# Will this change to a Trainium2 kernel pass its check?

The kernel runs 4 model parts in a row (falcon, t5enc, olmo, t5dec) on the 8 cores of one Trainium2 chip. It is written with Tile and Bass and kept as a source tree under src/, which a build step joins into one file. The check builds it, runs it in the instruction-level simulator with the race detector on, and compares the outputs with a reference. The source before the change passes.

## The change

~~~diff
--- a/src/falcon/down.py
+++ b/src/falcon/down.py
@@ -5,62 +5,48 @@
 from src.common.planner import Later, act_us, dve_us, mm_us
 from src.common.routes import ALL_ENGINES, NEAR_ENGINES, lanes_to_rank0, to_distance
 from src.falcon.config import DC, KF, NS
-def _down_order(s):
-    if s < NS - 1:
-        return [(i, 0, DC) for i in (1, 2, 3, 0)]
-    others = lambda lo, n: [(i, lo, n) for i in (1, 2, 3)]
-    own = [(0, lo, P) for lo in range(0, DC, P)]
-    return [*others(0, 256), own[0], *others(256, 128), *others(384, 128), *own[1:]]
 def plan_down(k, s):
-    rest = k.tile(f"rest{s}", [P, DC], F32, key="rest", plus=s * 2 * KB)
+    rest = k.rest[s] = k.tile(f"rest{s}", [P, DC], F32, key="rest", plus=s * 2 * KB)
     sum_base = lambda: k.nc.vector.tensor_tensor(rest[:], k.x2[s][:], k.b_down[:], ALU.add)
-    base = k.op(f"down{s}.base", {"dve": (0.6, k.scoped(f"down{s}", sum_base))}, [k.hid_ready[s][0]], 50 + s)
-    got, done = {c: base for c in range(0, DC, P)}, []
-    for n, (i, lo, width) in enumerate(_down_order(s)):
-        bank, cut, columns = ("acc", "s0", "acc", "s1")[n % 4], slice(lo, lo + width), range(lo, lo + width, P)
-        if s == NS - 1 and not i:
-            bank = "pv" if lo < 2 * P else "acc"
-        so_far = {got[c] for c in columns}
-        if i:
-            got.update(dict.fromkeys(columns, _plan_other(k, s, i, cut, bank, rest, so_far)))
-        else:
-            done.append((lo, width, _plan_own(k, s, cut, bank, rest, so_far)))
-    return done
-def _matmuls(k, s, i, cut, acc, f0, count):
-    pairs = ((k.hid[s][:, f, :], k.w_down[i][f // 4][:, f % 4, cut]) for f in range(f0, f0 + count))
-    return accumulate(k.nc, acc.opened()[:, : cut.stop - cut.start], pairs, start=f0 == 0, stop=f0 + count == KF)
-def _plan_own(k, s, cut, bank, rest, so_far):
-    name, width = f"down{s}.0.{cut.start}", cut.stop - cut.start
+    got = k.op(f"down{s}.base", {"dve": (0.6, k.scoped(f"down{s}", sum_base))}, [k.hid_ready[s][0]], 50 + s)
+    for i, bank in ((1, "acc"), (2, "s0"), (3, "acc")):
+        k.summed, k.sent = _plan_other(k, s, i, bank)
+        if s < NS - 1:
+            add = k.scoped(f"down{s}", lambda i=i: _add(k, s, i, rest[:]))
+            got = k.op(f"down{s}.{i}.add", {"dve": (dve_us(DC), add)}, [k.sent, got], 50 + s)
+    return _plan_own(k, s, got)
+def _add(k, s, i, out):
+    return k.nc.vector.tensor_tensor(out, k.rest[s][:], k.recv[s][:, i - 1, :], ALU.add)
+def _matmuls(k, s, i, acc, f0, count):
+    pairs = ((k.hid[s][:, f, :], k.w_down[i][f // 4][:, f % 4, :]) for f in range(f0, f0 + count))
+    return accumulate(k.nc, acc.opened()[:], pairs, start=f0 == 0, stop=f0 + count == KF)
+def _plan_own(k, s, got):
+    tag, bank = f"down{s}", "s1"
     acc = Later(lambda: k.tagged(bank, (P, DC), name="down"))
     steps = []
     for f0 in range(0, KF, 4):
         needs = [k.hid_ready[s][f0 // 4], k.ready_down[0][f0 // 4]]
-        steps.append((f0, mm_us(width, 4), lambda f0=f0: _matmuls(k, s, 0, cut, acc, f0, 4), needs))
-    first, prev = k.chain(name, f"down{s}", bank, steps, 50 + s)
-    final = lambda: k.nc.vector.tensor_tensor(k.final[s][:, cut], acc[:, :width], rest[:, cut], ALU.add)
-    cost = 0.1 + dve_us(width)
-    return k.op(f"{name}.final", {"dve": (cost, k.scoped(f"down{s}", final))}, [prev, *so_far], 5, closes=[first])
-def _plan_other(k, s, i, cut, bank, rest, so_far):
-    tag, lo, width = f"down{s}", cut.start, cut.stop - cut.start
+        steps.append((f0, mm_us(DC, 4), lambda f0=f0: _matmuls(k, s, 0, acc, f0, 4), needs))
+    first, prev = k.chain(f"{tag}.0", tag, bank, steps, 50 + s)
+    out = (k.final[s] if s < NS - 1 else k.rest[s])[:]
+    final = lambda: k.nc.vector.tensor_tensor(out, acc[:], k.rest[s][:], ALU.add)
+    return k.op(f"{tag}.final", {"dve": (0.1 + dve_us(DC), k.scoped(tag, final))}, [prev, got], 5, closes=[first])
+def _plan_other(k, s, i, bank):
+    tag = f"down{s}"
     acc = Later(lambda: k.tagged(bank, (P, DC), name="down"))
-    part = k.tile(f"part{s}_{i}_{lo}", [P, width], key="part", plus=((3 * s + i - 1) * DC + lo) * 2)
+    part = k.tile(f"part{s}_{i}", [P, DC], key="part", plus=(3 * s + i - 1) * DC * 2)
     def section():
         acc.open()
         done = {("act", 1): [part, acc[:]], ("pe", 1): [k.hid[s], *k.w_down[i]]}
         with k.relay.section(f"{tag}_{i}", done) as relay:
-            relay.step("pe", _matmuls(k, s, i, cut, acc, 0, KF))
+            relay.step("pe", _matmuls(k, s, i, acc, 0, KF))
             relay.wait(k.nc.scalar, "pe", 1)
-            relay.step("act", k.nc.scalar.copy(part[:], acc[:, :width]))
+            relay.step("act", k.nc.scalar.copy(part[:], acc[:]))
     deps = [*k.hid_ready[s], *k.ready_down[i]]
-    pe = k.op(f"{tag}.{i}.{lo}", {"pe": (mm_us(width, KF), k.scoped(tag, section))}, deps, 50 + s, opens=bank)
-    copied = k.op(f"{tag}.{i}.{lo}.copy", {"act": (act_us(width), lambda: None)}, [pe], 9, closes=[pe])
-    k.summed, k.sent = pe, _to_distance(k, s, i, cut, part, copied)
-    add = lambda: k.nc.vector.tensor_tensor(rest[:, cut], rest[:, cut], k.recv[s][:, i - 1, cut], ALU.add)
-    return k.op(f"{tag}.{i}.{lo}.add", {"dve": (dve_us(width), k.scoped(tag, add))}, [k.sent, *so_far], 50 + s)
-def _to_distance(k, s, i, cut, part, copied):
-    name, engines = f"part{s}_{i}_{cut.start}", ALL_ENGINES if i == 1 else NEAR_ENGINES
-    dst = k.recv[s][:, i - 1, cut]
-    return k.exchange(name, to_distance(name, engines, i, part[:], dst), "down", [dst], [copied], 8, 3.0)
+    pe = k.op(f"{tag}.{i}", {"pe": (mm_us(DC, KF), k.scoped(tag, section))}, deps, 50 + s, opens=bank)
+    copied = k.op(f"{tag}.{i}.copy", {"act": (act_us(DC), lambda: None)}, [pe], 9, closes=[pe])
+    name, engines, dst = f"part{s}_{i}", ALL_ENGINES if i == 1 else NEAR_ENGINES, k.recv[s][:, i - 1, :]
+    return pe, k.exchange(name, to_distance(name, engines, i, part[:], dst), "down", [dst], [copied], 8, 3.0)
 def plan_rows_to_all(k, s, ready, summed, sent):
     nc, tag = k.nc, f"rows{s}"
     turned = Later(lambda: k.tagged("st", (P, DC // P, P), BF16, name="rows_t"))
@@ -84,28 +70,29 @@
     q = k.op(f"{tag}.squares", {"act": (act_us(DC), k.scoped(tag, squares))}, [ready], 8)
     o = k.op(f"{tag}.out", {"dve": (0.7, k.scoped(tag, out))}, [t, q], 5, closes=[t])
     a = k.send(tag, send, [o, sent], 5, 12.0)
-    places = {0: k.final[s][:].unsqueeze(1), **{r: t[:] for r, t in k.natural[s].items()}}
-    _to_rank0(k, s, slice(0, DC), [ready, a], places)
-def _to_rank0(k, s, cut, deps, places):
-    name, width = f"natural{s}.{cut.start}", cut.stop - cut.start
-    runs = sorted(places)
-    def place(rank):
-        first = max(r for r in runs if r <= rank)
-        return places[first][:, rank - first, cut]
-    def send():
-        sets, piece = {name: range(1, 8)}, (k.final[s][:, cut], place)
-        to_rank0(k.ex, sets, [piece], own=False, lanes=lanes_to_rank0(small=width <= P), group="rows")
+    b = k.send(f"gather{s}", lambda: _send_rows(k, s), [ready, a], 5, 4.0)
+    k.op(f"store{s}", {"sp": (0.5, k.scoped(f"store{s}", lambda: _store_rows(k, s)))}, [b], 60)
+def _place(k, s, rank):
+    first = max(r for r in k.natural[s] if r <= rank)
+    return k.natural[s][first][:, rank - first, :]
+def _send_rows(k, s):
+    pieces = [(k.final[s][:], lambda rank: _place(k, s, rank))]
+    to_rank0(k.ex, {f"natural{s}": range(1, 8)}, pieces, own=False, lanes=lanes_to_rank0(small=False), group="rows")
+def _store_rows(k, s):
     pairs = []
-    for first in runs:
-        end = first + places[first].shape[1]
+    for first, places in {**k.natural[s], 0: k.final[s][:].unsqueeze(1)}.items():
+        end = first + places.shape[1]
         for lo, hi in ((first, min(end, 4)), (max(first, 4), end)):
             if lo < hi:
                 rows = slice((2 * s + lo // 4) * P, (2 * s + lo // 4 + 1) * P)
                 dst = k.prog.outs[0][rows, :].rearrange("p (c n) -> p c n", n=DC)
-                pairs.append((dst[:, lo % 4 : lo % 4 + hi - lo, cut], places[first][:, lo - first : hi - first, cut]))
-    arrived = k.send(f"gather{s}.{cut.start}", send, deps, 5, 4.0)
-    emit = k.scoped(f"store{s}", lambda: store_rows(k.tc, pairs))
-    k.op(f"store{s}.{cut.start}", {"sp": (0.5, emit)}, [arrived], 60)
-def plan_last_rows(k, s, lo, width, ready):
-    _to_rank0(k, s, slice(lo, lo + width), [ready], {0: k.rows[:]})
+                pairs.append((dst[:, lo % 4 : lo % 4 + hi - lo, :], places[:, lo - first : hi - first, :]))
+    store_rows(k.tc, pairs)
+def last_rows(k):
+    s = NS - 1
+    for i in (1, 2, 3):
+        _add(k, s, i, (k.final[s] if i == 3 else k.rest[s])[:])
+    _send_rows(k, s)
+    _store_rows(k, s)
+    k.ex.settle_all()
 
--- a/src/falcon/plan.py
+++ b/src/falcon/plan.py
@@ -11,7 +11,7 @@
     x=92, xn=100, h=108, w_qkv=124, v=148, ka=153, qa=161, pt=169, mix=181, junk=182,
     w_up2=92, w_up3=108,
     w_down1=124, w_down2=140, recv=156, part=168, rest=181,
-    nat0=81, nat1=116, nat2=76, nat2_6=123, nat2_7=180,
+    nat0=81, nat1=116, nat2=76, nat2_6=123, nat2_7=180, nat3=56, final3=63,
 )
 BANKS = dict(acc=(0, 1), s0=(2,), s1=(3,), st=(4,), pv=(6, 7))
 def plan():
--- a/src/falcon/stages.py
+++ b/src/falcon/stages.py
@@ -3,7 +3,7 @@
 from src.common.planner import Planned
 from src.falcon.attention import plan_attention, plan_exchange_mix
 from src.falcon.config import DC, NB, NS
-from src.falcon.down import plan_down, plan_last_rows, plan_rows_to_all
+from src.falcon.down import plan_down, plan_rows_to_all
 from src.falcon.mlp import plan_load_w_down, plan_load_w_up, plan_up
 from src.falcon.oproj import plan_ln2, plan_loads_o, plan_o_proj
 from src.falcon.plan import BANKS, plan
@@ -48,32 +48,29 @@
     k.planner.run()
     k.ex.settle_all()
 def down_and_rows(k, guest, landing_sums):
-    k.rows = k.tile("rows3", [P, 8, DC], key="rows", plus=3 * 8 * KB)
     k.final = [k.tile(f"final{s}", [P, DC], key="mix_src", plus=s * KB) for s in range(NS - 1)]
-    k.final.append(k.rows[:, 0, :])
+    k.final.append(k.tile(f"final{NS - 1}", [P, DC]))
     k.turned = [k.tile(f"turned{s}", [P, DC]) for s in range(NS - 1)]
     k.sums = [k.tile(f"sums{s}", [P, 1], F32) for s in range(NS - 1)]
     k.sum_cols, k.sum_rows = ([k.tile(f"sum_{name}{s}", [P, 32]) for s in range(NS - 1)] for name in ("cols", "rows"))
     for cols in k.sum_cols:
         k.nc.gpsimd.memset(cols[:], 0.0)
-    k.landing_sums = landing_sums()
+    k.landing_sums, k.rest = landing_sums(), {}
     k.xT = [k.tile(f"xT{s}", [P, 8, DC], key="rows", plus=s * 8 * KB) for s in range(NS - 1)]
-    counts = ((("nat0", 1, 7),), (("nat1", 1, 7),), (("nat2", 1, 5), ("nat2_6", 6, 1), ("nat2_7", 7, 1)))
-    k.natural = [{first: k.tile(name, [P, n, DC]) for name, first, n in slot} for slot in counts]
+    places = {"nat0": (0, 1, 7), "nat1": (1, 1, 7), "nat2": (2, 1, 5), "nat2_6": (2, 6, 1), "nat2_7": (2, 7, 1), "nat3": (3, 1, 7)}
+    k.natural = [{} for _ in range(NS)]
+    for name, (s, first, n) in places.items():
+        k.natural[s][first] = k.tile(name, [P, n, DC])
     k.recv = [k.tile(f"recv{s}", [P, 3, DC], key="recv", plus=s * 3 * KB) for s in range(NS)]
-    k.ex.open(33, [*k.recv, k.rows, *k.xT, *k.landing_sums, *(t for slot in k.natural for t in slot.values())])
-    behind_slot = guest(k, k.up_read[NS - 1][3])
-    done = {}
+    k.ex.open(24, [*k.recv, *k.xT, *k.landing_sums, *(t for slot in k.natural for t in slot.values())])
+    behind_slot, ready = guest(k, k.up_read[NS - 1][3]), {}
     for s in range(NS):
-        for lo, width, done[s] in plan_down(k, s):
-            if s < NS - 1:
-                behind_slot(s, done[s])
-            else:
-                plan_last_rows(k, s, lo, width, done[s])
+        ready[s] = plan_down(k, s)
+        if s < NS - 1:
+            behind_slot(s, ready[s])
         if s:
-            plan_rows_to_all(k, s - 1, done[s - 1], k.summed, k.sent)
+            plan_rows_to_all(k, s - 1, ready[s - 1], k.summed, k.sent)
     k.planner.run()
-    k.ex.settle_all()
     tiles = (k.xT[i // 2][:, block(i % 2, 4), :] for i in range(6))
     k.prog.next_x = NextX([t.rearrange("p c (b t) -> p (c b) t", t=P) for t in tiles], sums=k.landing_sums)
 
--- a/src/schedule.py
+++ b/src/schedule.py
@@ -1,5 +1,6 @@
 from functools import partial
 from src.common.program import program
+from src.falcon import down as falcon_down
 from src.falcon import stages as falcon
 from src.olmo import stages as olmo
 from src.t5dec import stages as t5dec
@@ -8,7 +9,7 @@
 STAGES = (
     ("falcon", falcon.up_to_hidden),
     ("falcon", falcon.down_and_rows, ("t5enc", t5enc.plan_early), ("t5enc", t5enc.landing_sums)),
-    ("t5enc", t5enc.start),
+    ("t5enc", t5enc.start, ("falcon", falcon_down.last_rows)),
     ("t5enc", t5enc.attention),
     ("t5enc", t5enc.hidden, ("olmo", olmo.load_half), ("t5dec", t5dec.load_source)),
     ("olmo", olmo.early),
--- a/src/t5enc/plan.py
+++ b/src/t5enc/plan.py
@@ -69,7 +69,7 @@
     return gain
 def weight(e, which, k, cols):
     return e.w_k[k // 8][:, k % 8, cols] if which == "w_k" else {"w_q": e.w_q, "w_v": e.w_v}[which][:, k, cols]
-def rest_loads(e):
+def load_bias(e):
     ins = e.ins
     strip = lambda h: bass.AP(ins["pos_bias"], h * NB, [[1, P], [1, STRIP]])
     loads = e.filled_parts("strip", HEADS, [P, STRIP], strip, "strips")
@@ -77,6 +77,8 @@
     e.g_m = e.tile("g_m", [P, 2])
     with e.nc.allow_non_contiguous_dma(reason="256 gains, 2 per partition"):
         e.stream.load([*loads, Load(e.g_m, ins["g_m"][:].rearrange("(m p) -> p m", p=P))])
+def rest_loads(e):
+    ins = e.ins
     rows = ins["w_o"][:, :].rearrange("(r p j) n -> p r j n", p=P, j=2)
     loads = [e.filled("w_o", [P, KD, CW], rows, lambda t: t[:].rearrange("p (r j) n -> p r j n", j=2))]
     halves = lambda key, k, n, name: e.filled_parts(
--- a/src/t5enc/stages.py
+++ b/src/t5enc/stages.py
@@ -9,7 +9,7 @@
 from src.t5enc.ffn import down, ffn_unit, ffn_up, send_hid, send_out, store_out
 from src.t5enc.oproj import ffn_columns, ffn_row, ffn_row_on_pool, ffn_stats, project_o, send_xy
 from src.t5enc.plan import (
-    RINGS, attention_tiles, early_tiles, ffn_tiles, plan, plan_first_loads, rest_loads, start_tiles,
+    RINGS, attention_tiles, early_tiles, ffn_tiles, load_bias, plan, plan_first_loads, rest_loads, start_tiles,
 )
 from src.t5enc.qkv import project_qk, project_v, row_broadcast, row_stats
 class Encoder(Layer):
@@ -39,12 +39,14 @@
     e.const.make("ones")
     nc.gpsimd.memset(e.ssq[3][:], 0.0)
     zero_one(nc, e.flip[:], [([[1, P]], 1 - P, 1)])
-def start(e):
+def start(e, last_rows):
     e.nc.scalar.preload_act_table_set("natural_log_exp_and_others")
     e.ring = e.banks(RINGS["start"])
     start_tiles(e)
+    load_bias(e)
+    run(START, start_steps(e))
+    last_rows()
     rest_loads(e)
-    run(START, start_steps(e))
     for i in range(NT):
         own_blocks(e.nc.gpsimd, e.xres[:, :, block(i)], e.xT[i], e.prog.pid(e.nc.gpsimd))
 def attention(e):
~~~

## Review

The diff adds the places nat3=56 and final3=63 in src/falcon/plan.py and keeps nat3, final3, recv3 and rest3 in use into t5enc.start. This look asks how src/falcon/plan.py turns these numbers into bytes, and which other falcon tiles have a place near 56 to 64.

~~~text
$ cat -n src/falcon/plan.py | sed -n '1,60p'
1	from src.common.arena import X_AT, Plan
2	from src.common.config import KB
3	SBUF = dict(
4	    w_up0=0, w_up1=16,
5	    x_late=0,
6	    h_in=16,
7	    w_o=32, mix_in=48,
8	    h2=64,
9	    x2=80,
10	    mix_src=88,
11	    x=92, xn=100, h=108, w_qkv=124, v=148, ka=153, qa=161, pt=169, mix=181, junk=182,
12	    w_up2=92, w_up3=108,
13	    w_down1=124, w_down2=140, recv=156, part=168, rest=181,
14	    nat0=81, nat1=116, nat2=76, nat2_6=123, nat2_7=180,
15	)
16	BANKS = dict(acc=(0, 1), s0=(2,), s1=(3,), st=(4,), pv=(6, 7))
17	def plan():
18	    fixed = {name: at * KB for name, at in SBUF.items()}
19	    return Plan({**fixed, "rows": X_AT["t5enc"]}, [(189 * KB, 204 * KB), (91 * KB, 92 * KB)])
~~~

Lines 3 to 19 of src/falcon/plan.py give kilobyte offsets: recv at 156, rest at 181, mix_in at 48, h2 at 64; the diff adds nat3 at 56 and final3 at 63. They do not show the t5enc places. The diff splits load_bias off rest_loads in src/t5enc/plan.py, so this look asks which bytes the start tiles and those loads take.

~~~text
$ cat -n src/t5enc/plan.py | sed -n '1,80p'
1	from concourse import bass
2	from src.common.arena import X_AT, Plan
3	from src.common.config import ALU, BF16, CW, D, F32, KB, KD, P, block
4	from src.common.planner import Later, dve_us
5	from src.common.stream import Load, by_blocks
6	from src.t5enc.config import (
7	    DH, FC, HEADS, NB, NF, NT, N_HID, N_NEXT, N_PB, N_PT, N_SEND, N_SN, N_XY, SSQ_GROUPS, STRIP, T,
8	)
9	SBUF = dict(
10	    w_g=0,
11	    strips=20,
12	    w_u=56,
13	    w_o=76, qt=84, kt=87,
14	    w_k=92, w_q=100, w_v=108,
15	    w_d=164,
16	)
17	MIX = 92 * KB
18	HID = (116 * KB, 126 * KB, 92 * KB, 102 * KB)
19	XYRAW = 136 * KB
20	SSQ = 189 * KB + 1344
21	SN = X_AT["olmo"]
22	PB = SN + N_SN * T * 4
23	PT = PB + N_PB * T * 2
24	BANKS = dict(pt=(0, 1), o=2, s=(4, 6))
25	RINGS = dict(start=(5, 2, 4, 3, 0, 1, 6, 7), attention=(3,), hand_over=(4, 5, 6, 7, 3), ffn=range(8))
26	def plan():
27	    fixed = {name: at * KB for name, at in SBUF.items()}
28	    for i in range(6):
29	        fixed |= {f"xy{i}": X_AT["t5enc"] + 4 * KB * i, f"mix{i}": MIX + 4 * KB * i, f"rows{i}": SN + 4 * KB * i}
30	        fixed[f"hid_all{i}"] = HID[i % N_HID]
31	    fixed |= {f"sn{n}": SN + T * 4 * n for n in range(N_SN)}
32	    fixed |= {f"pb{n}": PB + T * 2 * n for n in range(N_PB)}
33	    fixed |= {f"pt{n}": PT + T * 2 * n for n in range(N_PT)}
34	    fixed["xyraw"] = XYRAW
35	    at = 20 * KB
36	    for names, size in (
37	        (("gu0", "gu1", "gu2"), 4 * P), (("gl0", "gl1", "gl2"), 2 * P), (("rb2_0", "rb2_1"), 4 * P),
38	        (("hid0", "hid1", "hid2"), 10 * P), (("sst0", "sst1"), 512),
39	        ([f"outp{n}" for n in range(NT)], 2 * CW),
40	    ):
41	        for name in names:
42	            fixed[name], at = at, at + size
43	    fixed |= {"g_a": 204 * KB, "g_rows": 205 * KB - 256 - 128, "own": X_AT["olmo own"]}
44	    fixed |= {f"ssq_in{n}": SSQ + 512 * n for n in range(3)}
45	    rest = [(204 * KB + 32, 204 * KB + 896 - 256), (184 * KB, 189 * KB), (90 * KB, 92 * KB)]
46	    return Plan(fixed, [(189 * KB, SSQ), (SSQ + 2 * KB, 204 * KB), *rest], BANKS)
47	def plan_first_loads(e, host, after):
48	    nc, rows = e.nc, e.tile("g_rows", [KD, P])
49	    halves = e.filled_parts("w_k", 2, [P, 8, CW], lambda n: by_blocks(e.ins["w_k"][block(n, D // 2), :]), "w_k")
50	    w_q, w_v = (e.filled(name, [P, KD, CW], by_blocks(e.ins[name])) for name in ("w_q", "w_v"))
51	    e.w_k, e.w_q, e.w_v, e.g_a = [one.tile for one in halves], w_q.tile, w_v.tile, e.tile("g_a", [P, KD])
52	    emit = lambda: e.stream.soft(rows[:], e.ins["g_a"][:].rearrange("(k p) -> k p", p=P))
53	    loaded = host.op("t5enc.g_rows", {"pool": (1.0, emit)}, [after], 54, lag=16.0)
54	    turned = Later(lambda: host.tagged("st", (P, KD), BF16, name="gains_t"))
55	    turn = lambda: nc.tensor.transpose(turned.open()[:], rows[:], e.const.ident[0:KD, 0:KD])
56	    t = host.op("t5enc.turn_gains", {"pe": (0.1, turn)}, [loaded], 49, opens="st")
57	    copy = lambda: nc.vector.tensor_copy(e.g_a[:], turned[:])
58	    gains = host.op("t5enc.gains", {"dve": (0.1, copy)}, [t], 5, closes=[t])
59	    def gained(w, k, lo, n):
60	        by = e.g_a[:, k : k + n].unsqueeze(2).broadcast_to([P, n, CW])
61	        return lambda: nc.vector.tensor_tensor(w[:, lo : lo + n, :], w[:, lo : lo + n, :], by, ALU.mult)
62	    weights = ((("w_k", 0.5, halves[0], 0), ("w_k", 0.5, halves[1], 8)), (("w_q", 1.0, w_q, 0), ("w_v", 1.0, w_v, 0)))
63	    ready = {(n, k): host.load(f"t5enc.{n}{k}", size, [one], [after], prio=55) for n, size, one, k in sum(weights, ())}
64	    def gain(slot, behind):
65	        for n, _, one, k in weights[slot - 1] if slot else ():
66	            for lo in range(0, one.tile.shape[1], 2):
67	                ways = {"dve": (dve_us(2 * CW), gained(one.tile, k + lo, lo, 2))}
68	                host.op(f"t5enc.{n}{k + lo}.gained", ways, [ready[n, k], gains, behind], 95)
69	    return gain
70	def weight(e, which, k, cols):
71	    return e.w_k[k // 8][:, k % 8, cols] if which == "w_k" else {"w_q": e.w_q, "w_v": e.w_v}[which][:, k, cols]
72	def rest_loads(e):
73	    ins = e.ins
74	    strip = lambda h: bass.AP(ins["pos_bias"], h * NB, [[1, P], [1, STRIP]])
75	    loads = e.filled_parts("strip", HEADS, [P, STRIP], strip, "strips")
76	    e.bias = [one.tile for one in loads]
77	    e.g_m = e.tile("g_m", [P, 2])
78	    with e.nc.allow_non_contiguous_dma(reason="256 gains, 2 per partition"):
79	        e.stream.load([*loads, Load(e.g_m, ins["g_m"][:].rearrange("(m p) -> p m", p=P))])
80	    rows = ins["w_o"][:, :].rearrange("(r p j) n -> p r j n", p=P, j=2)
~~~

Lines 11, 12, 15 and 45 answer it in part: w_u begins at 56, w_d at 164, strips at 20, and the unplaced t5enc tiles may use 184 to 189, while diff and falcon plan put rest3 at 181+6=187 with DC floats per row. Lines 47 to 80 do not list start_tiles. This look asks what start_tiles and rest_loads place, and in what order.

~~~text
$ cat -n src/t5enc/plan.py | sed -n '80,150p'
80	    rows = ins["w_o"][:, :].rearrange("(r p j) n -> p r j n", p=P, j=2)
81	    loads = [e.filled("w_o", [P, KD, CW], rows, lambda t: t[:].rearrange("p (r j) n -> p r j n", j=2))]
82	    halves = lambda key, k, n, name: e.filled_parts(
83	        key, 2, [P, k, n], lambda half: by_blocks(ins[name][block(half, k * P), :]), key
84	    )
85	    w_g, w_u, w_d = halves("w_g", 8, FC, "w_gate"), halves("w_u", 8, FC, "w_up"), halves("w_d", 4 * NF, CW, "w_down")
86	    e.stream.load([*loads, w_g[0], w_u[0], w_g[1], w_u[1], *w_d])
87	    e.w_o = loads[0].tile
88	    e.w_g, e.w_u, e.w_d = ([one.tile for one in w] for w in (w_g, w_u, w_d))
89	def early_tiles(e):
90	    t = lambda name, shape, dtype=BF16: e.tile(name, [P, *shape], dtype)
91	    e.v, e.ssqcol, e.colf = t("v", [NT, HEADS, DH + 1]), e.tiles("ssqcol", 2, [P, 32]), t("colf", [32], F32)
92	    e.ssq.append(t("ssq_in3", [8 * 32 * len(SSQ_GROUPS[3])]))
93	    e.flip = t("flip", [P])
94	def start_tiles(e):
95	    t = lambda name, shape, dtype=BF16: e.tile(name, [P, *shape], dtype)
96	    e.xT, e.sums = e.prog.next_x.rows, e.prog.next_x.sums
97	    e.qt, e.kt = (e.tile(name, [P, 2, T]) for name in ("qt", "kt"))
98	    e.rb, e.xres = t("rb", [T], F32), t("xres", [2, T])
99	    e.mixq, e.mixt = e.tiles("mixq", 2, [P, CW]), e.tiles("mixt", 2, [P, 2 * P])
100	    e.xyp, e.sq = e.tiles("xyp", N_XY, [P, 2 * P]), e.tiles("sq", N_XY, [P, 2 * P])
101	    e.ssqrow = [t(f"ssqrow{n}", [32 * len(group)]) for n, group in enumerate(SSQ_GROUPS)]
102	    e.rowf, e.sumc = t("rowf", [32], F32), e.tiles("sumc", 2, [P, 8 * 32])
103	    e.ssx, e.rstd, e.split = t("ssx", [NT], F32), t("rstd", [NT], F32), t("split", [2 * NT])
104	    e.ssq2, e.rstd2, e.split2 = t("ssq2", [8 * NT], F32), t("rstd2", [NT], F32), t("split2", [2 * NT])
105	    e.nmax, e.rinv = t("nmax", [2 * 2 * NT], F32), t("rinv", [NT, HEADS], F32)
106	def attention_tiles(e):
107	    e.xy, e.mix = [], e.tiles("mix", 2, [P, 8, 2 * P])
108	    e.own = e.tile("own", [P, N_NEXT, CW])
109	    e.sn = e.tiles("sn", N_SN, [P, T], F32)
110	    e.pb, e.pt = e.tiles("pb", N_PB, [P, T]), e.tiles("pt", N_PT, [P, T])
111	def ffn_tiles(e):
112	    e.gu, e.gl, e.rb2 = e.tiles("gu", 3, [P, 2 * P]), e.tiles("gl", 3, [P, P]), e.tiles("rb2_", 2, [P, P], F32)
113	    e.hid, e.outp, e.sst = e.tiles("hid", N_SEND, [P, NF * P]), e.tiles("outp", NT, [P, CW]), e.tiles("sst", 2, [P, 256])
~~~

Lines 72 to 80 of src/t5enc/plan.py show loads without any wait named on earlier owners of the bytes. Independently of start_tiles, this look asks where the Plan class in src/common/arena.py is defined.

~~~text
$ grep -rnE 'class |def |X_AT|KB' src/common/arena.py
2:from src.common.config import BF16, F32, KB, P
6:X_AT = {"t5enc": 32 * KB, "olmo": 140 * KB, "olmo own": 31 * KB, "t5dec": 128 * KB}
7:def size_of(shape, dtype):
12:class Plan:
13:    def __init__(self, fixed, small, banks=()):
17:    def check(self):
20:    def leave(self, n):
22:    def place(self, key, size):
32:class Banks:
33:    def __init__(self, arena, order):
35:    def next(self, shape, dtype=F32, name="turn"):
39:class Arena:
40:    def __init__(self, sbuf, psum):
42:    def tile(self, plan, name, shape, dtype=BF16, key=None, plus=0, bufs=1):
47:    def bank(self, name, index, shape, dtype=F32):
~~~

Lines 94 to 105 list the start tiles; rb, xres and the later names have no place in lines 8 to 46, so Plan.place decides them. Line 6 of src/common/arena.py gives 32 KB for the t5enc rows. This look asks how Plan.place fills the small ranges and whether Arena.tile makes a new tile wait for older owners of its bytes.

~~~text
$ cat -n src/common/arena.py | sed -n '1,65p'
1	from concourse import mybir
2	from src.common.config import BF16, F32, KB, P
3	SBUF_BYTES = 212_480
4	BANK, BANKS = 2048, 8
5	CONST_AT = 209_792
6	X_AT = {"t5enc": 32 * KB, "olmo": 140 * KB, "olmo own": 31 * KB, "t5dec": 128 * KB}
7	def size_of(shape, dtype):
8	    size = mybir.dt.size(dtype)
9	    for n in shape[1:]:
10	        size *= n
11	    return -(-size // 32) * 32
12	class Plan:
13	    def __init__(self, fixed, small, banks=()):
14	        self.fixed, self.free, self.placed = fixed, [list(stretch) for stretch in small], {}
15	        self.banks = dict(banks)
16	        self.asked = set()
17	    def check(self):
18	        entries = {*self.fixed, *(("bank", name) for name in self.banks)}
19	        assert self.asked >= entries, entries - self.asked
20	    def leave(self, n):
21	        self.free[n][0] = self.free[n][1]
22	    def place(self, key, size):
23	        self.asked.add(key)
24	        if key in self.fixed:
25	            return self.fixed[key]
26	        if key not in self.placed:
27	            stretch = next((s for s in self.free if s[0] + size <= s[1]), None)
28	            assert stretch, f"no {size} bytes left for {key}: {self.free}"
29	            self.placed[key] = stretch[0]
30	            stretch[0] += size
31	        return self.placed[key]
32	class Banks:
33	    def __init__(self, arena, order):
34	        self.arena, self.order, self.turn = arena, list(order), 0
35	    def next(self, shape, dtype=F32, name="turn"):
36	        index = self.order[self.turn % len(self.order)]
37	        self.turn += 1
38	        return self.arena.bank(f"{name}_b{index}", index, shape, dtype)
39	class Arena:
40	    def __init__(self, sbuf, psum):
41	        self.sbuf, self.psum = sbuf, psum
42	    def tile(self, plan, name, shape, dtype=BF16, key=None, plus=0, bufs=1):
43	        size = size_of(shape, dtype)
44	        at = plan.place(key or name, size * bufs) + plus
45	        assert shape[0] <= P and at + size * bufs <= SBUF_BYTES, (name, at, size)
46	        return self.sbuf.tile(list(shape), dtype, name=name, offset=at, bufs=bufs)
47	    def bank(self, name, index, shape, dtype=F32):
48	        assert index * BANK + size_of(shape, dtype) <= BANKS * BANK, (name, index)
49	        return self.psum.tile(list(shape), dtype, name=name, offset=BANK * index)
~~~

The diff drops settle_all from the end of down_and_rows and calls it in last_rows, and lowers the count in ex.open from 33 to 24. This look asks where settle_all, open, settle and the count are defined and used over src.

~~~text
$ grep -rnE 'settle|ex\.open\(|def open|def exchange|def receive|def fire|def arrived|def to_rank0|def lanes_to_rank0|\bT = |DC =|N_XY =|STRIP =|HEADS =|SSQ_GROUPS =|NT =|NB =|def store_rows' src
src/common/handover.py:26:def store_rows(tc, pairs, **how):
src/common/handover.py:28:def to_rank0(ex, sets, pieces, *, own=True, lanes=reach, wait=True, group=None, stores=None):
src/common/routes.py:24:def lanes_to_rank0(small):
src/common/attention.py:3:def open_masked(nc, ps, mask, ident, **how):
src/common/exchange.py:18:    def open(self, slots, landing, alternate=False):
src/common/exchange.py:29:            self.settle_all()
src/common/exchange.py:37:            if self.over and name[0] != "settled":
src/common/exchange.py:47:            self.groups[name] = Group(self.slot(("settled", name)))
src/common/exchange.py:109:    def exchange(self, name, dst, src, pattern, group=None):
src/common/exchange.py:112:    def settle(self, name):
src/common/exchange.py:121:            self._settled(group, due[0], every)
src/common/exchange.py:124:                self._settled(group, due[rank_of(arm)], sources[rank_of(arm)])
src/common/exchange.py:125:    def _settled(self, group, count, sources):
src/common/exchange.py:128:    def settle_all(self, but=()):
src/common/exchange.py:131:                self.settle(name)
src/common/planner.py:90:    def open(self):
src/common/planner.py:93:    def opened(self):
src/common/planner.py:124:    def exchange(self, name, plan, group, zones, deps, prio, lag):
src/common/planner.py:129:    def settle(self, name, group, sent, us, prio):
src/common/planner.py:131:        return self.op(name, {"pool": (0.1, self.scoped(name, lambda: self.ex.settle(group)))}, [a], prio)
src/t5dec/stages.py:80:    st.ex.settle("sends")
src/t5dec/stages.py:93:    st.ex.settle("shared")
src/t5dec/config.py:2:T = 128
src/olmo/stages.py:82:    s.ex.settle_all(but=["sends"])
src/olmo/config.py:2:T = 256
src/olmo/config.py:3:NT = T // P
src/olmo/attention.py:24:def open_scores(s, i):
src/falcon/stages.py:23:    k.ex.open(18, [k.h_mid, k.h_in, *k.mix_in, *k.h2, *k.st2])
src/falcon/stages.py:42:            after.append(k.settle(f"settle_h2_{s - 1}", "h2", k.h2_in[s - 1], 8.0, 8.5))
src/falcon/stages.py:49:    k.ex.settle_all()
src/falcon/stages.py:64:    k.ex.open(33, [*k.recv, k.rows, *k.xT, *k.landing_sums, *(t for slot in k.natural for t in slot.values())])
src/falcon/stages.py:76:    k.ex.settle_all()
src/falcon/config.py:4:NB = T // P
src/falcon/config.py:8:DC = D // 4
src/falcon/ln1.py:104:        k.x_read.append(k.settle(f"settle_{tag}", tag, self.share[tag], 22.0, 8.5))
src/t5enc/stages.py:52:    e.ex.open(24, [*e.mix, *e.ssq, e.own])
src/t5enc/stages.py:149:            e.ex.settle(f"hidden{i % N_SEND}")
src/t5enc/config.py:3:NT = T // P
src/t5enc/config.py:8:NB = 2 * T - 1
src/t5enc/config.py:9:STRIP = T + (NT - 1) * P
(42 lines in all)
~~~

Lines 22 to 31 of src/common/arena.py answer it: first fit in order of first request; Arena.tile (lines 42 to 46) names no wait. The grep shows open at src/common/exchange.py:18, settling at line 29, and t5enc opening 24 slots at src/t5enc/stages.py:52. Sizes remain open, so this look asks for T, N_XY, HEADS and SSQ_GROUPS in src/t5enc/config.py.

~~~text
$ cat -n src/t5enc/config.py | sed -n '1,40p'
1	from src.common.config import ALL8, N_CORES, P
2	T, FF = 768, 5120
3	NT = T // P
4	HEADS, DH = 4, 64
5	FC = FF // N_CORES
6	NF = FC // P
7	RMS_EPS = 1e-6
8	NB = 2 * T - 1
9	STRIP = T + (NT - 1) * P
10	N_SN, N_PB, N_PT = 2, 4, 8
11	N_XY = 3
12	N_HID = 4
13	N_SEND = 3
14	SSQ_GROUPS = ((0,), (1,), (2, 3), (4, 5))
15	N_NEXT = 2
16	def input_shard_spec():
17	    cols = (None, ALL8)
18	    return {
19	        "w_q": cols, "w_k": cols, "w_v": cols, "pos_bias": (ALL8, None), "w_o": cols, "g_m": (ALL8,),
20	        "w_gate": cols, "w_up": cols, "w_down": cols,
21	    }
~~~

Hazards open so far: rest3 at 187 KB may share bytes with unplaced start tiles; settling moves past START; w_u may overtake nat3 and w_d recv3. src/common/exchange.py:18, 29 and 128 came from the grep. This look asks how slots, landing zones and counts are opened.

~~~text
$ cat -n src/common/exchange.py | sed -n '1,80p'
1	from contextlib import ExitStack
2	import concourse.bass as bass
3	from concourse import mybir
4	from src.common.config import CHIP, ENG, N_CORES
5	from src.common.routes import ARMS, address, mask_of, rank_of
6	BY_SENDER = dict(repeat="R p f -> S p R f")
7	ROWS = dict(repeat="R p f -> S (R p) f")
8	SPREAD = dict(repeat="R (i j) f -> S (R i) (j f)", sizes={"i": 16, "j": 8})
9	TOKENS = dict(rearrange="R (S t) c -> S (t R) c")
10	TOKENS_STACKED = dict(rearrange="R (S t) c -> S (R t) c")
11	OWN_SENDS = "own sends"
12	class Group:
13	    def __init__(self, slot):
14	        self.slot, self.due, self.sources = slot, dict.fromkeys(range(N_CORES), 0), {r: [] for r in range(N_CORES)}
15	class Exchange:
16	    def __init__(self, tc):
17	        self.tc, self.cc = tc, None
18	    def open(self, slots, landing, alternate=False):
19	        self.close()
20	        self.landing, self.block = [t[:] for t in landing], ExitStack()
21	        self.cc = self.block.enter_context(
22	            self.tc.collective(
23	                replica_groups=CHIP, sems=slots, shared_outs=self.landing, alternate_barrier_sems=alternate
24	            )
25	        )
26	        self.slots, self.owed, self.groups, self.sent, self.over, self.taken = {}, {}, {}, {}, [], 0
27	    def close(self):
28	        if self.cc is not None:
29	            self.settle_all()
30	            assert self.taken == len(self.cc.sems) and not self.owed, (self.taken, list(self.owed))
31	            self.block.close()
32	            self.cc = None
33	    def land(self, *tiles):
34	        self.landing.extend(t[:] for t in tiles)
35	    def slot(self, name):
36	        if name not in self.slots:
37	            if self.over and name[0] != "settled":
38	                self.slots[name] = self.over.pop(0)
39	            else:
40	                assert self.taken < len(self.cc.sems), f"{name}: the block has {self.taken} semaphores"
41	                self.slots[name], self.taken = self.cc.sems[self.taken], self.taken + 1
42	        return self.slots[name]
43	    def reuse(self, *names):
44	        self.over += [self.slots[name] for name in names]
45	    def _group(self, name):
46	        if name not in self.groups:
47	            self.groups[name] = Group(self.slot(("settled", name)))
48	        return self.groups[name]
49	    def _owe(self, name, rank, count, aps):
50	        counts, zones = self.owed.setdefault(name, (dict.fromkeys(range(N_CORES), 0), []))
51	        counts[rank] += count
52	        zones.extend(ap for ap in aps if not any(ap is one for one in zones))
53	    def broadcast(self, name, dst, src, pattern, group=None):
54	        one = group and self._group(group)
55	        count = self.cc.remote_dma_broadcast_einops(
56	            dst, src, remote_sem=self.slot(name), local_sem=one.slot if one else None, **pattern
57	        )
58	        trigger = self.cc.last_trigger.ins
59	        self.sent.setdefault(name, []).append(trigger)
60	        self.tc.add_to_no_dep_group(OWN_SENDS, trigger)
61	        for rank in range(N_CORES):
62	            self._owe(name, rank, count, [dst])
63	            if one:
64	                one.due[rank] += self.tc.nc.gpsimd.remote_dma_broadcast_local_sem_inc
65	                one.sources[rank].append(src)
66	    def send(self, plan, group=None, then=None, engines=(ENG.Pool,), forget=False):
67	        one, seen = group and self._group(group), set()
68	        steps = {rank: plan(rank) for rank in range(N_CORES)}
69	        for rank, sends in steps.items():
70	            for name, moves in sends:
71	                self.slot(name)
72	                for lanes, _, dsts in moves:
73	                    for to, dst in dsts:
74	                        self._owe(name, to, len(lanes), [dst])
75	        for arm in self.tc.SwitchCoreId(list(engines), n=ARMS):
76	            rank = rank_of(arm)
77	            for name, moves in steps[rank]:
78	                transfers, taken = [], 0
79	                for lanes, src, dsts in moves:
80	                    mask = mask_of(lanes)
~~~

The diff calls last_rows after run(START, start_steps(e)) in src/t5enc/stages.py, and the grep put the next open at line 52 there. What do the start steps before last_rows touch?

~~~text
$ cat -n src/t5enc/stages.py | sed -n '14,80p'
14	from src.t5enc.qkv import project_qk, project_v, row_broadcast, row_stats
15	class Encoder(Layer):
16	    def __init__(self, prog):
17	        super().__init__(prog, "t5enc", plan())
18	        self.rows, self.hid_all = {}, {}
19	    def next_bank(self):
20	        return self.ring.next([P, 512], name="ring")
21	def plan_early(e, host, after):
22	    early_tiles(e)
23	    gain = plan_first_loads(e, host, after)
24	    host.op("t5enc.constants", {"dve": (0.5, lambda: constants(e))}, [after], prio=95)
25	    host.op("t5enc.late_constants", {"pool": (4.0, lambda: late_constants(e))}, [after], prio=95)
26	    return gain
27	def landing_sums(e):
28	    e.ssq = [e.tile(f"ssq_in{n}", [P, 8 * 32 * len(SSQ_GROUPS[n])]) for n in range(3)]
29	    for ssq in e.ssq:
30	        e.nc.gpsimd.memset(ssq[:], 0.0)
31	    return [ssq[:, 0 : 8 * 32] for ssq in e.ssq]
32	def constants(e):
33	    nc = e.nc
34	    for col in (*e.ssqcol, e.colf):
35	        nc.vector.memset(col[:], 0.0)
36	    nc.vector.memset(e.v[:, :, :, DH : DH + 1], 1.0)
37	def late_constants(e):
38	    nc = e.nc
39	    e.const.make("ones")
40	    nc.gpsimd.memset(e.ssq[3][:], 0.0)
41	    zero_one(nc, e.flip[:], [([[1, P]], 1 - P, 1)])
42	def start(e):
43	    e.nc.scalar.preload_act_table_set("natural_log_exp_and_others")
44	    e.ring = e.banks(RINGS["start"])
45	    start_tiles(e)
46	    rest_loads(e)
47	    run(START, start_steps(e))
48	    for i in range(NT):
49	        own_blocks(e.nc.gpsimd, e.xres[:, :, block(i)], e.xT[i], e.prog.pid(e.nc.gpsimd))
50	def attention(e):
51	    attention_tiles(e)
52	    e.ex.open(24, [*e.mix, *e.ssq, e.own])
53	    attention_banks(e)
54	    e.ring = e.banks(RINGS["attention"])
55	    e.s = [e.bank("s", [P, 1024], n=n) for n in range(2)]
56	    run(ATTENTION, attention_steps(e))
57	def hidden(e, halves, sources):
58	    attention_banks(e)
59	    ffn_tiles(e)
60	    e.steps = {**attention_steps(e), **feed_forward_steps(e), "L": halves, "E": sources}
61	    e.ring = e.banks(RINGS["hand_over"])
62	    run(HAND_OVER, e.steps)
63	    e.ring = e.banks(RINGS["ffn"])
64	    run(HIDDEN, e.steps)
65	def rows(e, next_transposes):
66	    e.prog.next_x = NextX([e.rows[i][:].rearrange("p r c -> p (r c)") for i in range(N_NEXT)], e.own)
67	    e.prog.next_x.behind = e.hid_all[NT - 1][:]
68	    run(ROWS, {**e.steps, "I": next_transposes})
69	def last_stores(e):
70	    run(LAST_STORES, e.steps)
71	def attention_banks(e):
72	    e.pt_bank, e.o_bank = [e.bank("pt", [P, 512], n=n) for n in range(2)], e.bank("o", [P, 512])
73	def start_steps(e):
74	    evacs = []
75	    return {
76	        "U": lambda s: row_stats(e, s),
77	        "R": lambda i: row_broadcast(e, e.split[:, 2 * i : 2 * i + 2], e.rb[:, block(i)]),
78	        "K": lambda i: evacs.append(project_qk(e, "w_k", i)),
79	        "E": lambda i: evacs.pop(0)(),
80	        "Q": lambda i: project_qk(e, "w_q", i)(),
~~~

T=768, N_XY=3 and HEADS=4 came back. With CW=256, first fit puts sq2 up to byte 190976, rowf to 191104, sumc0 at 191104 to 191616 and sumc1 to 192128; rest3 likely fills 191488 to 193536. Slots: 33-6 part names-3 natural names=24. This look asks what Tile does when a new tile overlaps one still in use later.

~~~text
$ grep -rnE 'overlap|releas' docs
(library or docs, not printed)
~~~

By the same first fit sumc, ssq2, nmax, rinv and later g_m draw on 184 to 189 KB, while start_steps names row_stats for the step U. Independently of the Tile rule, this look asks which lines of src write or read sumc, rowf and the tiles requested after them, and where the step list START stands.

~~~text
$ grep -rnE '\be\.(sumc|ssq2|nmax|rinv|g_m|ssx|rowf)\b|^START =|def row_stats|class Layer|def tiles|CW = |^DC =|, DC =' src
src/common/config.py:10:CW = D // N_CORES
src/common/program.py:31:class Layer:
src/common/program.py:41:    def tiles(self, name, count, shape, dtype=BF16, **how):
src/falcon/config.py:8:DC = D // 4
src/t5enc/stages.py:83:START = "K0 K1 U0 R0 E0 U1 R1 E1 K2 R2 E2 K3 R3 E3 U2 K4 R4 E4 K5 R5 E5 Q0 V0"
src/t5enc/plan.py:77:    e.g_m = e.tile("g_m", [P, 2])
src/t5enc/plan.py:79:        e.stream.load([*loads, Load(e.g_m, ins["g_m"][:].rearrange("(m p) -> p m", p=P))])
src/t5enc/plan.py:102:    e.rowf, e.sumc = t("rowf", [32], F32), e.tiles("sumc", 2, [P, 8 * 32])
src/t5enc/plan.py:103:    e.ssx, e.rstd, e.split = t("ssx", [NT], F32), t("rstd", [NT], F32), t("split", [2 * NT])
src/t5enc/plan.py:104:    e.ssq2, e.rstd2, e.split2 = t("ssq2", [8 * NT], F32), t("rstd2", [NT], F32), t("split2", [2 * NT])
src/t5enc/plan.py:105:    e.nmax, e.rinv = t("nmax", [2 * 2 * NT], F32), t("rinv", [NT, HEADS], F32)
src/t5enc/attention.py:17:        sn, pb, nmax = e.sn[n % N_SN][:], e.pb[n % N_PB][:], e.nmax[:, n : n + 1]
src/t5enc/attention.py:36:    over_sums(e.nc, out, o[:, :, 0:DH], o[:, :, DH : DH + 1], e.rinv[:, i, :].unsqueeze(2), HEADS, DH)
src/t5enc/qkv.py:6:def row_stats(e, s):
src/t5enc/qkv.py:7:    two, columns = slice(2 * s, 2 * s + 2), e.sumc[s % 2]
src/t5enc/qkv.py:10:    e.nc.vector.tensor_reduce(out=e.ssx[:, two], in_=by_tile, axis=AX.XY, op=ALU.add)
src/t5enc/qkv.py:12:    inv_root_act(e.nc, e.rstd[:, two], e.ssx[:, two], 1.0 / D, RMS_EPS)
src/t5enc/qkv.py:15:    e.nc.vector.transpose(e.rowf[:], col[:])
src/t5enc/qkv.py:18:            out_rows[:, 32 * q : 32 * q + 32], e.rowf[32 * q : 32 * q + 1, :], channels=P
src/t5enc/oproj.py:15:        nc.vector.tensor_scalar(pay[:, block(m)], xy[:, m, :], e.g_m[:, m : m + 1], None, ALU.mult)
src/t5enc/oproj.py:47:        total = e.ssq2[:, 8 * i + n : 8 * i + 2 * n]
~~~

docs/trainium-docs/programming-models/02-tile.md line 48 says hand-placed tiles may overlap, and a first write waits for earlier-written tiles there; the rest was cut off. src/t5enc/qkv.py:7 shows row_stats using sumc for U0 and U1, before last_rows in the diff. This look asks whether that wait includes later uses of the older tile, and how such a cycle ends.

~~~text
$ cat -n docs/trainium-docs/programming-models/02-tile.md | sed -n '44,100p'
(library or docs, not printed)
~~~

Yes: by line 48 of 02-tile.md, where tiles placed by offset overlap, the first write into a tile waits for the last use of the tiles written there earlier, and line 62 names a compile-time deadlock for one related case. The sumc tiles meet rest3 on rest3's bytes, and the change puts rest3's last reads after START. The question left is whether the check stops with that cycle.

## Verdict

1. The change moves the last slot's adds, gather and store into last_rows, after run(START, ...). Before, rest3's uses belonged to down_and_rows, so they stood before START in program order.
2. src/falcon/plan.py:13 and the 2 KB per slot in plan_down put rest3 at 181+3*2=187 KB, byte 191488; with DC=512 (D=2048, likely) it ends at 193536. It stays in use until the third _add.
3. src/t5enc/plan.py:45 offers 184 to 189 KB to unplaced tiles. By first fit (src/common/arena.py:22-31, requests at lines 91-104), xyp1, xyp2 and sq0 to sq2 use five times 512 bytes from 188416, reaching 190976; rowf ends at 191104, sumc0 at 191616, sumc1 at 192128. Both sumc tiles overlap rest3.
4. src/t5enc/qkv.py:7 takes sumc for U0, U1 and U2 of START; line 10 runs a vector tensor_reduce, likely over it. Tile lets sumc's first write proceed only after rest3's last use. That use is a vector add in last_rows, behind the row_stats vector work in program order. The sumc write waits for the add, and the add for the reduction that needs sumc: a cycle.
5. Slots: 33-6-3=24 matches open(24). nat3 (56 to 63) and final3 (63) lie above xT (32 to 56); w_u and w_d load after last_rows. Settling order and the late gather's queue are not closed by the lines shown. The cycle weighs most: deadlock.

Forecast: deadlock.

## The check

~~~text
tile_stack_falcon_t5_olmo_t5dec.py: 50 modules, 3279 lines
E   concourse.bass_interp.DeadlockException: Deadlock detected!
E   Tile sumc0_11633 (needed by I-11726, InstStreamTranspose from src/t5enc/qkv.py:8) is waiting for a slot of tag 'offset=191104 bytes=512 bufs=1 align_bytes=32' of pool 'arena' (bufs=1); live tiles on the bytes of that tag's free slots: rest3_6850.
E   Tile g_m_11647 (needed by I-25646, InstRemoteWaitInc from src/common/stream.py:50) is waiting for a slot of tag 'offset=192512 bytes=32 bufs=1 align_bytes=32' of pool 'arena' (bufs=1); live tiles on the bytes of that tag's free slots: rest3_6850.
E   If tiles on the same bytes must be live at the same time, give one of them other bytes, for example with offset= or a larger ring window.
Core 0 deadlocked waiting for tile slot sumc0_11633 (space=SB, bytes=65536, tag=Some("offset=191104 bytes=512 bufs=1 align_bytes=32_arena_95")) in I-11726
Core 0 deadlocked waiting for tile slot g_m_11647 (space=SB, bytes=4096, tag=Some("offset=192512 bytes=32 bufs=1 align_bytes=32_arena_95")) in I-25646
(cores stuck: [0]; every core's waits and its program are in check.log)
1 failed
~~~

## Finding the cause

The output answers that the build stops on a cycle: sumc0 at 191104 and g_m at 192512 wait for rest3_6850. The settling, left open above, also moved behind START, while kt at 87 KB may meet final0 at 88 KB and final1 at 89 KB. This look asks whether a send's source stays in use until the settle call, in src/common/exchange.py.

~~~text
$ cat -n src/common/exchange.py | sed -n '80,140p'
80	                    mask = mask_of(lanes)
81	                    assert not mask & taken, (name, rank, lanes)
82	                    taken |= mask
83	                    to = []
84	                    for core, dst in dsts:
85	                        rid, pnc = address(arm, core, mask)
86	                        to.append(bass.Dst(dst, rid=rid, pnc=pnc, write_sem=self.slot(name).sem))
87	                    transfers.append(bass.RemoteDMATransfer(dma_engine_mask=mask, srcs=[src], dsts=to))
88	                    if one and rank not in seen:
89	                        one.sources[rank].append(src)
90	                sent = self.cc.remote_dma_fused(transfers, local_sem=one.slot if one else None)
91	                if forget:
92	                    self.tc.declare_no_dep(sent.ins, group=OWN_SENDS, reason="no bytes in common with them")
93	                if one and rank not in seen:
94	                    one.due[rank] += taken.bit_count()
95	            seen.add(rank)
96	            if then:
97	                then(rank)
98	    def arrive(self, name, aps=None, hold=False):
99	        counts, zones = self.owed.pop(name)
100	        assert len(set(counts.values())) == 1, (name, counts)
101	        return self.cc.wait_inc(
102	            self.slot(name), counts[0], acquire=zones if aps is None else aps, block_collective=hold
103	        )
104	    def arrive_at(self, rank, name, aps):
105	        return self.cc.wait_inc(self.slot(name), self.owed[name][0][rank], acquire=aps)
106	    def forget_owed(self, names):
107	        for name in names:
108	            self.owed.pop(name, None)
109	    def exchange(self, name, dst, src, pattern, group=None):
110	        self.broadcast(name, dst, src, pattern, group)
111	        return self.arrive(name)
112	    def settle(self, name):
113	        group = self.groups[name]
114	        due, group.due = group.due, dict.fromkeys(range(N_CORES), 0)
115	        sources, group.sources = group.sources, {r: [] for r in range(N_CORES)}
116	        if len(set(due.values())) == 1:
117	            every = []
118	            for ap in (ap for r in range(N_CORES) for ap in sources[r]):
119	                if not any(ap is one for one in every):
120	                    every.append(ap)
121	            self._settled(group, due[0], every)
122	        elif any(due.values()):
123	            for arm in self.tc.SwitchCoreId([ENG.Pool], n=ARMS):
124	                self._settled(group, due[rank_of(arm)], sources[rank_of(arm)])
125	    def _settled(self, group, count, sources):
126	        if count:
127	            self.cc.wait_inc(group.slot, count, acquire_for_writing=sources, block_collective=True)
128	    def settle_all(self, but=()):
129	        for name in self.groups:
130	            if name not in but:
131	                self.settle(name)
132	    def forget(self, name, inst):
133	        for trigger in self.sent[name]:
134	            every = mybir.DependencyQuery.ANY_SYNC
135	            self.tc.declare_no_dep(inst.ins, trigger, query=every, reason="the arrivals cover this core's own block")
136	        return inst
137	    def forget_all(self, inst):
138	        self.tc.declare_no_dep(inst.ins, group=OWN_SENDS, reason="the arrivals cover this core's own block")
139	        return inst
~~~

src/common/handover.py:26 and 28 came from the earlier grep and define store_rows and to_rank0, which last_rows calls through _send_rows and _store_rows. Independently of the settle code, this look asks whether to_rank0 waits for arrivals at the call and which queue store_rows uses.

~~~text
$ cat -n src/common/handover.py | sed -n '1,60p'
1	import concourse.bass as bass
2	from src.common.config import CW, ENG, P
3	from src.common.exchange import BY_SENDER, SPREAD, TOKENS
4	from src.common.routes import ARMS, rank_of, reach
5	class NextX:
6	    def __init__(self, rows, own=None, sums=None):
7	        self.rows, self.own, self.sums, self.behind = rows, own, sums, None
8	def columns_to_all(ex, name, x, src, group=None):
9	    ex.broadcast(name, x, src, BY_SENDER, group)
10	def tokens_to_all(ex, name, x, src, group=None):
11	    ex.broadcast(name, x, src, SPREAD, group)
12	def own_tokens(ex, name, own, src, group=None):
13	    ex.exchange(name, own, src, TOKENS, group)
14	def own_columns(engine, out, x, pid):
15	    engine.tensor_copy(out, x[:, bass.ds(pid * CW, CW)])
16	def own_blocks(engine, out, x, pid):
17	    pairs = x.rearrange("p (r m) t -> p r m t", m=CW // P)
18	    engine.tensor_copy(out.unsqueeze(1), pairs[:, bass.ds(pid, 1), :, :])
19	def on_rank0(tc, engine, emit):
20	    for arm in tc.SwitchCoreId([engine], n=ARMS):
21	        if rank_of(arm) == 0:
22	            emit()
23	def _store(tc, pairs, **how):
24	    for out, rows in pairs:
25	        tc.nc.sync.dma_start(out=out, in_=rows, **how)
26	def store_rows(tc, pairs, **how):
27	    on_rank0(tc, ENG.SP, lambda: _store(tc, pairs, **how))
28	def to_rank0(ex, sets, pieces, *, own=True, lanes=reach, wait=True, group=None, stores=None):
29	    name_of = {rank: name for name, ranks in sets.items() for rank in ranks}
30	    def plan(rank):
31	        if rank == 0 and not own or rank not in name_of:
32	            return []
33	        return [(name_of[rank], [(lanes(rank, 0), src, [(0, dst(rank))])]) for src, dst in pieces]
34	    def then(rank):
35	        if rank != 0 or not wait:
36	            return
37	        for name, ranks in sets.items():
38	            if name is not None:
39	                ex.arrive_at(0, name, [dst(r) for r in ranks for _, dst in pieces])
40	            if stores:
41	                _store(ex.tc, stores(ranks))
42	    ex.send(plan, group, then, (ENG.Pool, ENG.SP) if stores else (ENG.Pool,))
43	    if wait:
44	        ex.forget_owed(sets)
~~~

The earlier lines 11 and 13 of src/falcon/plan.py put mix at 181, junk at 182 and rest at 181. This look asks which falcon lines create tiles with those keys or read rest, so that another order of the four rest slots can be judged.

~~~text
$ grep -rnE 'key="(rest|part|w_up|mix|mix_src)|"(junk|mix|rest|part|w_down)|k\.rest|k\.final|k\.natural|w_down|^D = |NS = |NS,' src/falcon
src/falcon/stages.py:7:from src.falcon.mlp import plan_load_w_down, plan_load_w_up, plan_up
src/falcon/stages.py:16:    k.w_up, k.ready_up, k.w_down, k.ready_down = {}, {}, {}, {}
src/falcon/stages.py:20:    k.mix_in = [k.tile(f"mix_in{s}", [P, 8, 2, P], key="mix_in", plus=s * 4 * KB) for s in range(NS)]
src/falcon/stages.py:28:    k.junk = [(k.tile(f"junk{n}", [P, 512], key="junk", plus=n * KB), None) for n in range(2)]
src/falcon/stages.py:29:    mix_src = [k.tile(f"mix_src{s}", [P, 2, 2, P], key="mix_src", plus=s * KB) for s in range(NS)]
src/falcon/stages.py:44:    plan_load_w_down(k, 1, qkv(6), 1.7, pace=k.hid_ready[1][1])
src/falcon/stages.py:45:    plan_load_w_down(k, 2, mixed, 1.8)
src/falcon/stages.py:46:    plan_load_w_down(k, 3, k.up_read[3][0:1], 1.9)
src/falcon/stages.py:47:    plan_load_w_down(k, 0, k.up_read[3][1:2], 2.0)
src/falcon/stages.py:51:    k.final = [k.tile(f"final{s}", [P, DC], key="mix_src", plus=s * KB) for s in range(NS - 1)]
src/falcon/stages.py:52:    k.final.append(k.tile(f"final{NS - 1}", [P, DC]))
src/falcon/stages.py:58:    k.landing_sums, k.rest = landing_sums(), {}
src/falcon/stages.py:61:    k.natural = [{} for _ in range(NS)]
src/falcon/stages.py:63:        k.natural[s][first] = k.tile(name, [P, n, DC])
src/falcon/stages.py:65:    k.ex.open(24, [*k.recv, *k.xT, *k.landing_sums, *(t for slot in k.natural for t in slot.values())])
src/falcon/down.py:9:    rest = k.rest[s] = k.tile(f"rest{s}", [P, DC], F32, key="rest", plus=s * 2 * KB)
src/falcon/down.py:19:    return k.nc.vector.tensor_tensor(out, k.rest[s][:], k.recv[s][:, i - 1, :], ALU.add)
src/falcon/down.py:21:    pairs = ((k.hid[s][:, f, :], k.w_down[i][f // 4][:, f % 4, :]) for f in range(f0, f0 + count))
src/falcon/down.py:31:    out = (k.final[s] if s < NS - 1 else k.rest[s])[:]
src/falcon/down.py:32:    final = lambda: k.nc.vector.tensor_tensor(out, acc[:], k.rest[s][:], ALU.add)
src/falcon/down.py:37:    part = k.tile(f"part{s}_{i}", [P, DC], key="part", plus=(3 * s + i - 1) * DC * 2)
src/falcon/down.py:40:        done = {("act", 1): [part, acc[:]], ("pe", 1): [k.hid[s], *k.w_down[i]]}
src/falcon/down.py:48:    name, engines, dst = f"part{s}_{i}", ALL_ENGINES if i == 1 else NEAR_ENGINES, k.recv[s][:, i - 1, :]
src/falcon/down.py:55:        transposes(nc, ((t[:, b, :], k.final[s][:, block(b)]) for b in range(DC // P)), k.const.ident[:])
src/falcon/down.py:57:        square_sums(nc, k.turned[s][:], k.final[s][:], k.sums[s][:])
src/falcon/down.py:76:    first = max(r for r in k.natural[s] if r <= rank)
src/falcon/down.py:77:    return k.natural[s][first][:, rank - first, :]
src/falcon/down.py:79:    pieces = [(k.final[s][:], lambda rank: _place(k, s, rank))]
src/falcon/down.py:83:    for first, places in {**k.natural[s], 0: k.final[s][:].unsqueeze(1)}.items():
src/falcon/down.py:94:        _add(k, s, i, (k.final[s] if i == 3 else k.rest[s])[:])
src/falcon/config.py:5:NS = 4
src/falcon/config.py:19:        "w_down": (DIE, None), "b_down": (DIE,),
src/falcon/mlp.py:18:def plan_load_w_down(k, i, deps, prio, pace=None):
src/falcon/mlp.py:21:        return k.ins["w_down"][part * 4 * P : (part + 1) * 4 * P, bass.ds(column, DC)]
src/falcon/mlp.py:22:    key = ("w_up1", "w_down1", "w_down2", "w_up0")[i]
src/falcon/mlp.py:23:    k.w_down[i], k.ready_down[i] = _plan_parts(k, key, [P, 4, DC], columns, f"w_down{i}", deps, prio, pace)
src/falcon/plan.py:13:    w_down1=124, w_down2=140, recv=156, part=168, rest=181,
src/falcon/attention.py:43:            unordered(k.tc, one, writer, "junk is never read")
src/falcon/attention.py:101:    mix = k.tile("mix", [P, HC, DH], bufs=2)
src/falcon/attention.py:118:    return _op(k, j, "mix", {"act": (0.6, out_act), "dve": (0.5, out_dve)}, [b], 0.0, closes=[opener])
(42 lines in all)
~~~

The output names InstStreamTranspose from src/t5enc/qkv.py:8 as the instruction that needs sumc0. Whether more tiles than sumc0 and g_m were blocked behind rest3 is not shown there. This look asks which waits on tiles check.log lists.

~~~text
$ grep -rnE 'waiting for a slot|waiting for tile|rest3|live tiles|final[0-3]_|nat[0-3]' check.log
65487:Core 0 deadlocked waiting for tile slot sumc0_11633 (space=SB, bytes=65536, tag=Some("offset=191104 bytes=512 bufs=1 align_bytes=32_arena_95")) in instruction I-11726
65488:Core 0 deadlocked waiting for tile slot g_m_11647 (space=SB, bytes=4096, tag=Some("offset=192512 bytes=32 bufs=1 align_bytes=32_arena_95")) in instruction I-25646
81316:I-11962:  PL RemoteDMAHostgenTriggerAnt deps=[I-11960,I-94] no_sync_deps=[I-11192,I-11343,I-11318,I-11293,I-11268,I-11419,I-11394,I-11243,I-11218,I-11369,I-11344,I-11193,I-11319,I-11294,I-11420,I-11269,I-11244,I-11395,I-11370,I-11219,I-11194,I-11345,I-11320,I-11295,I-11270,I-11421,I-11396,I-11245,I-11220,I-11371,
81318:I-11963:  PL RemoteDMAHostgenTriggerAnt deps=[I-11960,I-94] no_sync_deps=[I-11192,I-11343,I-11318,I-11293,I-11268,I-11419,I-11394,I-11243,I-11218,I-11369,I-11344,I-11193,I-11319,I-11294,I-11420,I-11269,I-11244,I-11395,I-11370,I-11219,I-11194,I-11345,I-11320,I-11295,I-11270,I-11421,I-11396,I-11245,I-11220,I-11371,
81320:I-11964:  PL RemoteDMAHostgenTriggerAnt deps=[I-11960,I-94] no_sync_deps=[I-11192,I-11343,I-11318,I-11293,I-11268,I-11419,I-11394,I-11243,I-11218,I-11369,I-11344,I-11193,I-11319,I-11294,I-11420,I-11269,I-11244,I-11395,I-11370,I-11219,I-11194,I-11345,I-11320,I-11295,I-11270,I-11421,I-11396,I-11245,I-11220,I-11371,
81322:I-11965:  PL RemoteDMAHostgenTriggerAnt deps=[I-11960,I-94] no_sync_deps=[I-11192,I-11343,I-11318,I-11293,I-11268,I-11419,I-11394,I-11243,I-11218,I-11369,I-11344,I-11193,I-11319,I-11294,I-11420,I-11269,I-11244,I-11395,I-11370,I-11219,I-11194,I-11345,I-11320,I-11295,I-11270,I-11421,I-11396,I-11245,I-11220,I-11371,
81324:I-11966:  PL RemoteWaitInc deps=[I-6824,I-94] no_sync_deps=[I-11192,I-11343,I-11318,I-11293,I-11268,I-11419,I-11394,I-11243,I-11218,I-11369,I-11344,I-11193,I-11319,I-11294,I-11420,I-11269,I-11244,I-11395,I-11370,I-11219,I-11194,I-11345,I-11320,I-11295,I-11270,I-11421,I-11396,I-11245,I-11220,I-11371,I-11346,I-1119
81326:I-11967:  PL RemoteDMAHostgenTriggerAnt deps=[I-11960,I-94] no_sync_deps=[I-11192,I-11343,I-11318,I-11293,I-11268,I-11419,I-11394,I-11243,I-11218,I-11369,I-11344,I-11193,I-11319,I-11294,I-11420,I-11269,I-11244,I-11395,I-11370,I-11219,I-11194,I-11345,I-11320,I-11295,I-11270,I-11421,I-11396,I-11245,I-11220,I-11371,
81328:I-11968:  PL RemoteDMAHostgenTriggerAnt deps=[I-11960,I-94] no_sync_deps=[I-11192,I-11343,I-11318,I-11293,I-11268,I-11419,I-11394,I-11243,I-11218,I-11369,I-11344,I-11193,I-11319,I-11294,I-11420,I-11269,I-11244,I-11395,I-11370,I-11219,I-11194,I-11345,I-11320,I-11295,I-11270,I-11421,I-11396,I-11245,I-11220,I-11371,
81330:I-11969:  PL RemoteDMAHostgenTriggerAnt deps=[I-11960,I-94] no_sync_deps=[I-11192,I-11343,I-11318,I-11293,I-11268,I-11419,I-11394,I-11243,I-11218,I-11369,I-11344,I-11193,I-11319,I-11294,I-11420,I-11269,I-11244,I-11395,I-11370,I-11219,I-11194,I-11345,I-11320,I-11295,I-11270,I-11421,I-11396,I-11245,I-11220,I-11371,
[cut]
~~~

Lines 112 to 127 of exchange.py answer it in part: settle waits with acquire_for_writing on the listed sources; check.log shows sumc0 and g_m as the waiting tiles. This look asks what lib/concourse/tile.py says of acquire_for_writing, since kt at 87 to 90 KB overlaps final0 and final1, which are now settled after START.

~~~text
$ grep -rnE 'acquire_for_writing|block_collective' lib/concourse/tile.py
(library or docs, not printed)
~~~

Swapping the rest slots would put rest3 at 181 to 183 KB. src/falcon/plan.py also has rest, junk and mix from 181 on; this separate look asks where rest_loads, which loads the halves of w_d at 164, and the guest calls stand in src.

~~~text
$ grep -rnE '\("(falcon|t5enc|olmo|t5dec)", |last_rows|rest_loads|load_bias' src
src/schedule.py:10:    ("falcon", falcon.up_to_hidden),
src/schedule.py:11:    ("falcon", falcon.down_and_rows, ("t5enc", t5enc.plan_early), ("t5enc", t5enc.landing_sums)),
src/schedule.py:12:    ("t5enc", t5enc.start, ("falcon", falcon_down.last_rows)),
src/schedule.py:13:    ("t5enc", t5enc.attention),
src/schedule.py:14:    ("t5enc", t5enc.hidden, ("olmo", olmo.load_half), ("t5dec", t5dec.load_source)),
src/schedule.py:15:    ("olmo", olmo.early),
src/schedule.py:16:    ("t5enc", t5enc.rows, ("olmo", olmo.transposes)),
src/schedule.py:17:    ("olmo", olmo.load_ahead, ("t5dec", t5dec.load_keys)),
src/schedule.py:18:    ("t5enc", t5enc.last_stores),
src/schedule.py:19:    ("olmo", olmo.queries_keys_values),
src/schedule.py:20:    ("olmo", olmo.attention, ("t5dec", t5dec.fill)),
src/schedule.py:21:    ("olmo", olmo.output_projection, ("t5dec", t5dec.fill)),
src/schedule.py:22:    ("t5dec", t5dec.early),
src/schedule.py:23:    ("olmo", olmo.hidden),
src/schedule.py:24:    ("t5dec", t5dec.early_rest),
src/schedule.py:25:    ("olmo", olmo.down_and_rows, ("t5dec", t5dec.fill)),
src/schedule.py:26:    ("t5dec", t5dec.load_behind_x),
src/schedule.py:27:    ("t5dec", t5dec.self_attention, *(("olmo", work) for work in (olmo.last_sums, olmo.last_scales, olmo.last_rows))),
src/schedule.py:28:    ("t5dec", t5dec.cross),
src/schedule.py:29:    ("t5dec", t5dec.feed_forward),
src/t5dec/stages.py:55:def self_attention(st, last_sums, last_scales, last_rows):
src/t5dec/stages.py:68:    last_rows()
src/olmo/stages.py:201:def last_rows(s):
src/falcon/down.py:91:def last_rows(k):
src/t5enc/stages.py:12:    RINGS, attention_tiles, early_tiles, ffn_tiles, load_bias, plan, plan_first_loads, rest_loads, start_tiles,
src/t5enc/stages.py:42:def start(e, last_rows):
src/t5enc/stages.py:46:    load_bias(e)
src/t5enc/stages.py:48:    last_rows()
src/t5enc/stages.py:49:    rest_loads(e)
src/t5enc/plan.py:72:def load_bias(e):
src/t5enc/plan.py:80:def rest_loads(e):
~~~

The grep in lib/concourse/tile.py pointed to lines 733 to 806 for acquire_for_writing, and src/schedule.py:12 runs last_rows inside start. This look asks whether the settle wait keeps final0 and final1 in use, so that kt's first write inside START would wait for it.

~~~text
$ cat -n lib/concourse/tile.py | sed -n '728,807p'
(library or docs, not printed)
~~~

Beside the settle wait, the sending side of plan_rows_to_all and last_rows bears on final0 and final1. Lines 73 to 97 of src/falcon/down.py hold a part that the change rewrote; this look asks which sends belong to which group, and which sources they list.

~~~text
$ cat -n src/falcon/down.py | sed -n '46,98p'
46	    pe = k.op(f"{tag}.{i}", {"pe": (mm_us(DC, KF), k.scoped(tag, section))}, deps, 50 + s, opens=bank)
47	    copied = k.op(f"{tag}.{i}.copy", {"act": (act_us(DC), lambda: None)}, [pe], 9, closes=[pe])
48	    name, engines, dst = f"part{s}_{i}", ALL_ENGINES if i == 1 else NEAR_ENGINES, k.recv[s][:, i - 1, :]
49	    return pe, k.exchange(name, to_distance(name, engines, i, part[:], dst), "down", [dst], [copied], 8, 3.0)
50	def plan_rows_to_all(k, s, ready, summed, sent):
51	    nc, tag = k.nc, f"rows{s}"
52	    turned = Later(lambda: k.tagged("st", (P, DC // P, P), BF16, name="rows_t"))
53	    def turn():
54	        t = turned.open()
55	        transposes(nc, ((t[:, b, :], k.final[s][:, block(b)]) for b in range(DC // P)), k.const.ident[:])
56	    def squares():
57	        square_sums(nc, k.turned[s][:], k.final[s][:], k.sums[s][:])
58	    def out():
59	        nc.vector.tensor_copy(k.turned[s][:].rearrange("p (b t) -> p b t", t=P), turned[:])
60	        in_two(nc.vector, k.sum_cols[s][:, 0:2], k.sums[s][:])
61	        nc.vector.transpose(k.sum_rows[s][:], k.sum_cols[s][:])
62	    def send():
63	        columns_to_all(k.ex, tag, k.xT[s][:], k.turned[s][:], group="rows")
64	        k.ex.arrive(tag)
65	        landing = k.landing_sums[s].rearrange("p (r c) -> p r c", r=8)
66	        for n in range(2):
67	            columns_to_all(k.ex, f"sums{s}", landing[n:P:32], k.sum_rows[s][n:P:32, :], group="rows")
68	        k.ex.arrive(f"sums{s}", [k.landing_sums[s]])
69	    t = k.op(f"{tag}.turn", {"pe": (mm_us(P, 4), k.scoped(tag, turn))}, [ready, summed], 49, opens="st")
70	    q = k.op(f"{tag}.squares", {"act": (act_us(DC), k.scoped(tag, squares))}, [ready], 8)
71	    o = k.op(f"{tag}.out", {"dve": (0.7, k.scoped(tag, out))}, [t, q], 5, closes=[t])
72	    a = k.send(tag, send, [o, sent], 5, 12.0)
73	    b = k.send(f"gather{s}", lambda: _send_rows(k, s), [ready, a], 5, 4.0)
74	    k.op(f"store{s}", {"sp": (0.5, k.scoped(f"store{s}", lambda: _store_rows(k, s)))}, [b], 60)
75	def _place(k, s, rank):
76	    first = max(r for r in k.natural[s] if r <= rank)
77	    return k.natural[s][first][:, rank - first, :]
78	def _send_rows(k, s):
79	    pieces = [(k.final[s][:], lambda rank: _place(k, s, rank))]
80	    to_rank0(k.ex, {f"natural{s}": range(1, 8)}, pieces, own=False, lanes=lanes_to_rank0(small=False), group="rows")
81	def _store_rows(k, s):
82	    pairs = []
83	    for first, places in {**k.natural[s], 0: k.final[s][:].unsqueeze(1)}.items():
84	        end = first + places.shape[1]
85	        for lo, hi in ((first, min(end, 4)), (max(first, 4), end)):
86	            if lo < hi:
87	                rows = slice((2 * s + lo // 4) * P, (2 * s + lo // 4 + 1) * P)
88	                dst = k.prog.outs[0][rows, :].rearrange("p (c n) -> p c n", n=DC)
89	                pairs.append((dst[:, lo % 4 : lo % 4 + hi - lo, :], places[:, lo - first : hi - first, :]))
90	    store_rows(k.tc, pairs)
91	def last_rows(k):
92	    s = NS - 1
93	    for i in (1, 2, 3):
94	        _add(k, s, i, (k.final[s] if i == 3 else k.rest[s])[:])
95	    _send_rows(k, s)
96	    _store_rows(k, s)
97	    k.ex.settle_all()
~~~

lib/concourse/tile.py lines 742 to 745 answer in part: acquire_for_writing names buffers that are read by peers (through RDMA or from Shared HBM) or by local_sem= sends of this core, and it holds back later writes to them by this core; but those lines do not show whether a settle after START keeps final0 in use for kt, which stays open. Mirroring the four rest slots puts rest3 at 181 to 183 KB, below the range from 184. Does the build then order START?

The build stops because sumc0 (offset 191104, 512 bytes) and g_m (offset 192512, 32 bytes) wait for slots on whose bytes rest3_6850 is live. src/falcon/down.py:9 puts rest3 at 181 KB plus 3 times 2 KB, byte 191488, while src/t5enc/plan.py:45 gives 184 to 189 KB to unplaced tiles of START. The change made last_rows the last user of rest3 (src/falcon/down.py:91-94) and calls it at src/t5enc/stages.py:48, after start_steps and load_bias. So the transpose of src/t5enc/qkv.py:8 waits for rest3's last vector add, and that add stands behind row_stats in program order. Before the change, rest3 had its last use in down_and_rows. Slots 0 to 2 have their last use in that stage, so they may lie above 184 KB.

~~~diff
--- a/src/falcon/down.py
+++ b/src/falcon/down.py
@@ -6,7 +6,7 @@
 from src.common.routes import ALL_ENGINES, NEAR_ENGINES, lanes_to_rank0, to_distance
 from src.falcon.config import DC, KF, NS
 def plan_down(k, s):
-    rest = k.rest[s] = k.tile(f"rest{s}", [P, DC], F32, key="rest", plus=s * 2 * KB)
+    rest = k.rest[s] = k.tile(f"rest{s}", [P, DC], F32, key="rest", plus=(NS - 1 - s) * 2 * KB)
     sum_base = lambda: k.nc.vector.tensor_tensor(rest[:], k.x2[s][:], k.b_down[:], ALU.add)
     got = k.op(f"down{s}.base", {"dve": (0.6, k.scoped(f"down{s}", sum_base))}, [k.hid_ready[s][0]], 50 + s)
     for i, bank in ((1, "acc"), (2, "s0"), (3, "acc")):
~~~

The build should no longer report sumc0 or g_m waiting for rest3, since rest3 ends at 183 KB and w_d, loaded after last_rows, is the next user of those bytes. The check likely passes; the remaining doubt is kt over final0 and final1, whose sends are settled only in last_rows.

~~~text
tile_stack_falcon_t5_olmo_t5dec.py: 50 modules, 3279 lines
E   concourse.bass_interp.DeadlockException: Deadlock detected!
E   Tile ssx_11635 (needed by I-11727, InstTensorReduce from src/t5enc/qkv.py:10) is waiting for a slot of tag 'offset=208832 bytes=32 bufs=1 align_bytes=32' of pool 'arena' (bufs=1); live tiles on the bytes of that tag's free slots: sum_rows1_6800.
E   If tiles on the same bytes must be live at the same time, give one of them other bytes, for example with offset= or a larger ring window.
Core 0 deadlocked waiting for tile slot ssx_11635 (space=SB, bytes=4096, tag=Some("offset=208832 bytes=32 bufs=1 align_bytes=32_arena_95")) in I-11727
(cores stuck: [0]; every core's waits and its program are in check.log)
1 failed
~~~

The run answers that START is past sumc0 but the build still stops: ssx at 208832 waits for sum_rows1_6800. Line 67 of src/falcon/down.py sends sum_rows in group rows, and settle lists it as a source. This look asks which lines of src use sum_rows, so that the settle call is confirmed or ruled out as its last user.

~~~text
$ grep -rnE 'sum_rows|group="rows"|"rows"|\.settle_all|settle\(' src
src/common/exchange.py:29:            self.settle_all()
src/common/exchange.py:112:    def settle(self, name):
src/common/exchange.py:131:                self.settle(name)
src/common/planner.py:129:    def settle(self, name, group, sent, us, prio):
src/common/planner.py:131:        return self.op(name, {"pool": (0.1, self.scoped(name, lambda: self.ex.settle(group)))}, [a], prio)
src/t5dec/stages.py:80:    st.ex.settle("sends")
src/t5dec/stages.py:93:    st.ex.settle("shared")
src/olmo/stages.py:82:    s.ex.settle_all(but=["sends"])
src/olmo/stages.py:139:    fill("rows")
src/falcon/stages.py:42:            after.append(k.settle(f"settle_h2_{s - 1}", "h2", k.h2_in[s - 1], 8.0, 8.5))
src/falcon/stages.py:49:    k.ex.settle_all()
src/falcon/stages.py:55:    k.sum_cols, k.sum_rows = ([k.tile(f"sum_{name}{s}", [P, 32]) for s in range(NS - 1)] for name in ("cols", "rows"))
src/falcon/stages.py:59:    k.xT = [k.tile(f"xT{s}", [P, 8, DC], key="rows", plus=s * 8 * KB) for s in range(NS - 1)]
src/falcon/down.py:61:        nc.vector.transpose(k.sum_rows[s][:], k.sum_cols[s][:])
src/falcon/down.py:63:        columns_to_all(k.ex, tag, k.xT[s][:], k.turned[s][:], group="rows")
src/falcon/down.py:67:            columns_to_all(k.ex, f"sums{s}", landing[n:P:32], k.sum_rows[s][n:P:32, :], group="rows")
src/falcon/down.py:80:    to_rank0(k.ex, {f"natural{s}": range(1, 8)}, pieces, own=False, lanes=lanes_to_rank0(small=False), group="rows")
src/falcon/down.py:97:    k.ex.settle_all()
src/falcon/plan.py:19:    return Plan({**fixed, "rows": X_AT["t5enc"]}, [(189 * KB, 204 * KB), (91 * KB, 92 * KB)])
src/falcon/ln1.py:104:        k.x_read.append(k.settle(f"settle_{tag}", tag, self.share[tag], 22.0, 8.5))
src/t5enc/stages.py:151:            e.ex.settle(f"hidden{i % N_SEND}")
src/t5enc/ffn.py:73:        columns_to_all(e.ex, f"rows{i}", e.rows[i][:], src, group="rows")
src/t5enc/ffn.py:74:        own_tokens(e.ex, f"own{i}", e.own[:, i, :], src, group="rows")
src/t5enc/ffn.py:77:        to_rank0(e.ex, {f"rows{i}": range(8)}, [piece], wait=hi == CW, group="rows")
~~~

The grep answers it: sum_rows is written at src/falcon/down.py:61 and sent at line 67 in group rows, and the settle_all that covers those sends in that block now stands at line 97, after START. Settling the first slots at the end of down_and_rows keeps last_rows as it is. Does START then find these sources free?

ssx at 208832 (32 bytes) waits for sum_rows1_6800, so the tensor_reduce of src/t5enc/qkv.py:10 cannot start. src/falcon/down.py:67 sends sum_rows in group rows with local_sem, and src/common/exchange.py:65 keeps it among the sources until settle passes them to wait_inc (line 127). The change removed k.ex.settle_all() from the end of down_and_rows and put one into last_rows (src/falcon/down.py:97), which follows START and the vector adds of the last slot. The settle is thus the last user of sum_rows1, behind row_stats, which needs ssx: a second cycle of the same kind, likely also for kt over final0 and final1. Settling twice is possible, since lines 114 and 115 reset the counts and sources of the group.

~~~diff
--- a/src/falcon/stages.py
+++ b/src/falcon/stages.py
@@ -71,6 +71,7 @@
         if s:
             plan_rows_to_all(k, s - 1, ready[s - 1], k.summed, k.sent)
     k.planner.run()
+    k.ex.settle_all()
     tiles = (k.xT[i // 2][:, block(i % 2, 4), :] for i in range(6))
     k.prog.next_x = NextX([t.rearrange("p c (b t) -> p (c b) t", t=P) for t in tiles], sums=k.landing_sums)
 
~~~

The build should no longer report ssx waiting for sum_rows1, because the sources of slots 0 to 2 are settled before START, while the last slot's adds, gather and store stay behind START. The second settle_all covers the natural3 sends. The check likely passes.

~~~text
tile_stack_falcon_t5_olmo_t5dec.py: 50 modules, 3280 lines
Relative error of output 0 in the simulator: 4.741e-03
Relative error of output 1 in the simulator: 6.374e-03
Relative error of output 2 in the simulator: 7.238e-03
Relative error of output 3 in the simulator: 8.209e-03
1 passed
~~~

The fix was run again with one part left out at a time (lines of the changed kernel):
- src/falcon/down.py:9: needed; without it: E   concourse.bass_interp.DeadlockException: Deadlock detected!
- src/falcon/stages.py:74: needed; without it: E   concourse.bass_interp.DeadlockException: Deadlock detected!

## Why

The change ran last_rows after START. src/falcon/down.py:9 put rest3 at byte 191488, inside sumc0 (191104 to 191616), so the transpose at src/t5enc/qkv.py:8 waited for rest3, which last_rows still had to read; the first build reported this. With rest3 at 181 KB the build stopped on ssx, on bytes of sum_rows1, a send source that settle_all, moved into last_rows, passes to its wait. A settle_all before START let the check pass; with either edit left out a deadlock returned. The runs do not isolate g_m or kt.

The first try slipped in doubting kt alone: the late settle also kept sum_rows1 in use.

Both printed deadlocks named a START tile on bytes of a falcon tile last used after START; the source before ended those uses before START, and the version that passed put rest3 at 181 KB and a settle_all before START.

Read before the verdict: src/falcon/plan.py:1-60, src/t5enc/plan.py:1-80, src/t5enc/plan.py:80-150, src/common/arena.py:1-65, src/t5enc/config.py:1-40, src/common/exchange.py:1-80, src/t5enc/stages.py:14-80, docs/trainium-docs/programming-models/02-tile.md:44-100.
